# Will this change to a Trainium2 kernel pass its check?

The kernel runs 3 model parts in a row (olmo, olmoed, whisper) on the 8 cores of one Trainium2 chip. It is written with Tile and Bass and kept as a source tree under src/, which a build step joins into one file. The check builds it, runs it in the instruction-level simulator with the race detector on, and compares the outputs with a reference. The source before the change passes.

## The change

~~~diff
--- a/src/olmo/ffn.py
+++ b/src/olmo/ffn.py
@@ -50,8 +50,10 @@
     for q in range(FT // 2):
         for n in range(4):
             down_sum(k, ps[n], i, n, range(2 * q, 2 * q + 2))
+        yield
     for n in range(4):
         down_copy(k, ps[n], i, n, copies[n])
+    yield
 def down_units(k, i, banks, copies):
     def half(n, h):
         k.fill.flush()
--- a/src/olmo/loads.py
+++ b/src/olmo/loads.py
@@ -31,7 +31,8 @@
     for lo, hi in zip(cuts, cuts[1:]):
         for j in range(2):
             t = k.tile(f"w{'gu'[j]}{lo}", [P, hi - lo, 2, F], area="gate_up")
-            k.gu_loads.append(Load((t, views[j][:, lo:hi, :, :])))
+            parts = ((t, t[:, r - lo], views[j][:, r]) for r in range(lo, hi))
+            k.gu_loads.append(Load(*parts, piece=2048))
             for r in range(lo, hi):
                 k.wgu[j, r], k.wgu_tile[j, r] = t[:, r - lo, :, :], t
     k.wd = [k.tile(f"wd{q}", [P, 2, D], area="down") for q in range(4)]
--- a/src/olmo/stages.py
+++ b/src/olmo/stages.py
@@ -66,18 +66,21 @@
     values(k, 0)
     for h in range(H):
         probabilities(k, 0, h)
-    query_or_key(k, "k", 1, range(13, KT))
     probs_T(k, 0)
     send_mix(k, 0)
+    query_or_key(k, "k", 1, range(13, KT))
     send_statistics(k, 1)
     k.stream(k.gu_loads[2:4], behind=k.ex.let_go(k.mixT[0][0:1, 0, 0:1]), depth=DEPTH)
-    late_constants(k)
     values(k, 1)
-def second_attention(k):
+def output_projection(k):
     act, dve = copies(k, "AD")
+    k.x2T = [k.tile(f"x2T{i}", [P, KT, P], area="over", at=4 * i) for i in range(NT)]
+    o_project(k, 0)
+    k.stream([*k.gu_loads[4:], *k.down_loads], behind=k.ex.let_go(k.ys[0][0:1, 0:1]), depth=DEPTH)
     qk_scales(k, 1)
     kh, qh = scale_keys(k, 1), scale_queries(k, 1)
     open_scores(k, 1)
+    x_part(k, 0)
     heads_T(k, kh, k.kT, 1, 3, dve)
     heads_T(k, qh, k.qT, 1, 0, act)
     scores(k, 1)
@@ -85,54 +88,53 @@
     for h in range(H):
         maxima(k, 1, h)
         exps(k, 1, h)
-def output_projection(k):
-    k.x2T = [k.tile(f"x2T{i}", [P, KT, P], area="over", at=4 * i) for i in range(NT)]
-    o_project(k, 0)
+    keep_warm_in(k, 4, k.x2ps[0, 0][:])
     for h in range(H):
         probabilities(k, 1, h)
     probs_T(k, 1)
     send_mix(k, 1)
-    x_part(k, 0)
-    k.stream([*k.gu_loads[4:], *k.down_loads], behind=k.ex.let_go(k.ys[0][0:1, 0:1]), depth=DEPTH)
-    keep_warm_in(k, 6, k.x2ps[0, 0][:])
+    late_constants(k)
 def hidden(k):
     y_norm(k, 0)
     y_part(k, 0)
     gate_up_open(k, 0)
-    gate_up(k, 0, range(0, 3))
+    gate_up(k, 0, range(0, 9))
     o_project(k, 1)
     load_own_rows(k)
-    gate_up(k, 0, range(3, 4))
+    gate_up(k, 0, range(9, 11))
     x_part(k, 1)
-    gate_up(k, 0, range(4, 9))
-    y_norm(k, 1)
-    y_part(k, 1)
-    gate_up_open(k, 1)
-    for t in range(9, 14):
-        gate_up(k, 0, (t,))
-        gate_up(k, 1, (t - 9,))
+    gate_up(k, 0, range(11, 14))
     k.nc.scalar.preload_act_table_set("silu_and_others")
     finish_hidden(k, 0, range(14, KT))
     k.nc.scalar.preload_act_table_set("natural_log_exp_and_others")
     for i in range(NT):
         k.ex.send(k.y_own[i][:], k.ys[i][:], "part0", rearrange="R (S t) c -> S (t R) c")
-    gate_up(k, 1, (5,))
 def first_sums(k):
     k.tile("late", [P, 4, CW], F32, area="over", at=24)
     k.part = [[k.tile(f"part{i}_{n}", [P, 512], area="over", at=12 + 4 * i + n) for n in range(4)] for i in range(NT)]
-    down_by_arrival(k, 0, (0, 1, 2, 3), copies(k, "ADAD"))
+    down = down_by_arrival(k, 0, (0, 1, 2, 3), copies(k, "ADAD"))
+    for _ in range(2):
+        next(down)
+    y_norm(k, 1)
+    y_part(k, 1)
+    gate_up_open(k, 1)
+    gate_up(k, 1, (0,))
+    next(down)
+    gate_up(k, 1, (1,))
+    next(down)
+    next(down)
     k.ex.arrive("part0")
     return k.ex.let_go(*(t[0:1, 0:1] for t in k.part[0]))
 def first_rows(k, next_x):
-    gate_up(k, 1, range(6, 10))
+    gate_up(k, 1, range(2, 6))
     square_rows(k, fold_partials(k, 0, 1), 0)
     own_sums(k, 0, 0)
     own_rows(k, 0)
-    gate_up(k, 1, (10,))
+    gate_up(k, 1, (6,))
     norm_and_add(k, 0, 2, k.tile("rows0", [P, CW])[:])
     rows_to_all(k, k.rows0[:], next_x)
     sent = k.ex.let_go(k.rows0[0:1, 0:1])
-    gate_up(k, 1, range(11, 14))
+    gate_up(k, 1, range(7, 14))
     k.nc.scalar.preload_act_table_set("silu_and_others")
     finish_hidden(k, 1, range(14, KT))
     k.nc.scalar.preload_act_table_set("natural_log_exp_and_others")
--- a/src/olmoed/attention.py
+++ b/src/olmoed/attention.py
@@ -17,7 +17,7 @@
     sum_squares(k, k.st[:, i : i + 1], k.ps_qk[i][:], k.tile(f"st_junk{i}", [T, DC], F32, "early")[:], k.rstd[:])
 def send_row_sums(k):
     ps, mine = k.turn([2, T]), k.tile("st_mine", [2, T], F32, "early")
-    send_sums(k, ps[:], mine[:], k.st[:], k.st_every[:], "sums")
+    return send_sums(k, ps[:], mine[:], k.st[:], k.st_every[:], "sums")
 def turn_heads(k, i):
     tmp = [k.tile(f"rot_{m}", TURNS, F32, "junk", at=n) for n, m in enumerate("ab")]
     k.qk[i] = k.tile(f"qk{i}", TURNS, area="early")
--- a/src/olmoed/loads.py
+++ b/src/olmoed/loads.py
@@ -15,32 +15,37 @@
         *((k.gqk_row, k.gqk_row[:, i], as_row(ins[g])) for i, g in enumerate(("g_qn", "g_kn"))),
         (k.g_m_rows, ins["g_m"].rearrange("(n a j f) -> a n j f", n=8, a=16, j=8)),
     )
+def blocks(t, src):
+    return Load(*((t, t[:, b], block) for b, block in enumerate(src)))
 def gate_up_loads(k, c, names, experts=range(XC)):
     loads = []
     for n in names:
         for e in experts:
             at = 8 * e + 32 * (n == "w_up")
             src = k.ins[n][e].rearrange("(c i p j) f -> c i p j f", c=2, i=4, j=2)
-            for i in range(4):
-                t = k.w[n, e, c, i] = k.tile(f"{n}{e}_{c}{i}", [128, 2, F], area=f"gu{c}", at=at + 2 * i)
-                loads.append(Load((t, src[c, i])))
+            for h in range(2):
+                t = k.tile(f"{n}{e}_{c}{h}", [128, 2, 2, F], area=f"gu{c}", at=at + 4 * h)
+                loads.append(blocks(t, [src[c, 2 * h + i] for i in range(2)]))
+                for i in range(2):
+                    k.w[n, e, c, 2 * h + i] = t[:, i]
     return loads
 def down_loads(k):
     loads = []
     for x in range(XT):
         src = k.ins["w_down"][x].rearrange("(h p j) f -> h p j f", h=2, j=2)
-        for h in range(2):
-            t = k.tile(f"wd{x}_{h}", [128, 2, DT], area="gu0", at=4 * x + 2 * h)
-            loads.append(Load((t, src[h])))
-            for j in range(2):
-                k.wd[x, 2 * h + j] = t[:, j]
+        for hs in [(0, 1)] if x < XT - 1 else [(0,), (1,)]:
+            t = k.tile(f"wd{x}_{hs[0]}", [128, len(hs), 2, DT], area="gu0", at=4 * x + 2 * hs[0])
+            loads.append(blocks(t, [src[h] for h in hs]))
+            for h in hs:
+                for j in range(2):
+                    k.wd[x, 2 * h + j] = t[:, h - hs[0], j]
     return loads
 def head_loads(k, name):
     src, w, loads = k.ins[name].rearrange("(b p i) n -> b p i n", b=4, i=4), [], []
-    for b in range(4):
-        t = k.tile(f"{name}_{b}", [128, 4, DC], area="attn")
-        loads.append(Load((t, src[b])))
-        w += [t[:, i] for i in range(4)]
+    for h in range(2):
+        t = k.tile(f"{name}_{h}", [128, 2, 4, DC], area="attn")
+        loads.append(blocks(t, [src[2 * h + b] for b in range(2)]))
+        w += [t[:, b, i] for b in range(2) for i in range(4)]
     setattr(k, name, w)
     return loads
 def out_loads(k):
--- a/src/olmoed/stages.py
+++ b/src/olmoed/stages.py
@@ -6,7 +6,7 @@
 from src.olmoed.config import DC, F, T
 from src.olmoed.constants import own_tokens, spread_expert_gain, spread_gates, spread_input_gain
 from src.olmoed.experts import exchange_hidden, gate_up_half, gather_tokens, hidden, token_rms
-from src.olmoed.loads import down_loads
+from src.olmoed.loads import down_loads, expert_loads
 from src.olmoed.outproj import send_partial_rows, send_residual_rows
 from src.olmoed.qkv import input_rms, project, transpose_x
 from src.olmoed.routing import assign_slots, count_tokens, slot_scales, slots_on_partitions
@@ -24,7 +24,8 @@
     for i, w in enumerate((k.w_q, k.w_k)):
         project(k, k.ps_qk[i][:], w)
         row_sum(k, i)
-    send_row_sums(k)
+    sent = send_row_sums(k)
+    k.stream(expert_loads(k), behind=sent)
     for i in range(2):
         turn_heads(k, i)
     project(k, k.ps_v[:], k.w_v)
--- a/src/schedule.py
+++ b/src/schedule.py
@@ -25,16 +25,15 @@
         olmo_stages.start(olmo)
         olmo_stages.queries_and_keys(olmo)
         olmo_stages.attention(olmo)
-        olmo_stages.second_attention(olmo)
         olmo_stages.output_projection(olmo)
         olmoed_constants(olmoed)
         olmoed.stream([olmoed_loads.small_load(olmoed)])
         olmo_stages.hidden(olmo)
         sent = olmo_stages.first_sums(olmo)
         loads = olmoed_loads.attention_loads(olmoed)
-        olmoed.stream(loads[:5], behind=sent)
+        olmoed.stream(loads[:2], behind=sent)
         sent = olmo_stages.first_rows(olmo, olmoed.x)
-        olmoed.stream(loads[5:] + olmoed_loads.expert_loads(olmoed), behind=sent)
+        olmoed.stream(loads[2:], behind=sent)
         olmoed.fill = olmo.fill
         olmoed_plan.receive(olmoed, olmo)
         olmoed_stages.prepare(olmoed)
~~~

## Review

Nothing has been printed yet besides the change itself. Which files does src/ hold, so that the stages, the loads and the memory areas that the change touches can be opened one by one?

~~~text
$ wc -l src/*
     1 src/NAME
   206 src/build.py
    54 src/common/arena.py
    33 src/common/constants.py
    88 src/common/exchange.py
    13 src/common/handover.py
    20 src/common/isa.py
    12 src/common/norms.py
    43 src/common/order.py
    27 src/common/place.py
    36 src/common/products.py
    35 src/common/program.py
    28 src/common/rope.py
    27 src/common/route.py
    14 src/common/softmax.py
    42 src/common/stream.py
    24 src/main.py
    54 src/olmo/attention.py
    19 src/olmo/config.py
    28 src/olmo/constants.py
    65 src/olmo/ffn.py
    19 src/olmo/final.py
    42 src/olmo/loads.py
    51 src/olmo/oproj.py
    43 src/olmo/plan.py
    42 src/olmo/qkv.py
   147 src/olmo/stages.py
    59 src/olmoed/attention.py
    24 src/olmoed/config.py
    36 src/olmoed/constants.py
    57 src/olmoed/down.py
    61 src/olmoed/experts.py
    54 src/olmoed/loads.py
    14 src/olmoed/outproj.py
    69 src/olmoed/overflow.py
    33 src/olmoed/plan.py
    16 src/olmoed/qkv.py
    44 src/olmoed/routing.py
    60 src/olmoed/stages.py
    66 src/schedule.py
    19 src/whisper/config.py
   122 src/whisper/cross_attn.py
    76 src/whisper/cross_kv.py
    66 src/whisper/layernorm.py
    40 src/whisper/loads.py
    31 src/whisper/masks.py
    41 src/whisper/mlp.py
    40 src/whisper/plan.py
    84 src/whisper/self_attn.py
    50 src/whisper/stages.py
    41 src/whisper/vectors.py
  2416 total
~~~

The listing shows 51 files, with src/olmo/stages.py at 147 lines as the centre of the change. What do the later olmo stages, lines 81 to 147, do with the tiles, the exchanges and the streams?

~~~text
$ cat -n src/olmo/stages.py | sed -n '81,147p'
81	    heads_T(k, kh, k.kT, 1, 3, dve)
82	    heads_T(k, qh, k.qT, 1, 0, act)
83	    scores(k, 1)
84	    softmax_tiles(k, 1)
85	    for h in range(H):
86	        maxima(k, 1, h)
87	        exps(k, 1, h)
88	def output_projection(k):
89	    k.x2T = [k.tile(f"x2T{i}", [P, KT, P], area="over", at=4 * i) for i in range(NT)]
90	    o_project(k, 0)
91	    for h in range(H):
92	        probabilities(k, 1, h)
93	    probs_T(k, 1)
94	    send_mix(k, 1)
95	    x_part(k, 0)
96	    k.stream([*k.gu_loads[4:], *k.down_loads], behind=k.ex.let_go(k.ys[0][0:1, 0:1]), depth=DEPTH)
97	    keep_warm_in(k, 6, k.x2ps[0, 0][:])
98	def hidden(k):
99	    y_norm(k, 0)
100	    y_part(k, 0)
101	    gate_up_open(k, 0)
102	    gate_up(k, 0, range(0, 3))
103	    o_project(k, 1)
104	    load_own_rows(k)
105	    gate_up(k, 0, range(3, 4))
106	    x_part(k, 1)
107	    gate_up(k, 0, range(4, 9))
108	    y_norm(k, 1)
109	    y_part(k, 1)
110	    gate_up_open(k, 1)
111	    for t in range(9, 14):
112	        gate_up(k, 0, (t,))
113	        gate_up(k, 1, (t - 9,))
114	    k.nc.scalar.preload_act_table_set("silu_and_others")
115	    finish_hidden(k, 0, range(14, KT))
116	    k.nc.scalar.preload_act_table_set("natural_log_exp_and_others")
117	    for i in range(NT):
118	        k.ex.send(k.y_own[i][:], k.ys[i][:], "part0", rearrange="R (S t) c -> S (t R) c")
119	    gate_up(k, 1, (5,))
120	def first_sums(k):
121	    k.tile("late", [P, 4, CW], F32, area="over", at=24)
122	    k.part = [[k.tile(f"part{i}_{n}", [P, 512], area="over", at=12 + 4 * i + n) for n in range(4)] for i in range(NT)]
123	    down_by_arrival(k, 0, (0, 1, 2, 3), copies(k, "ADAD"))
124	    k.ex.arrive("part0")
125	    return k.ex.let_go(*(t[0:1, 0:1] for t in k.part[0]))
126	def first_rows(k, next_x):
127	    gate_up(k, 1, range(6, 10))
128	    square_rows(k, fold_partials(k, 0, 1), 0)
129	    own_sums(k, 0, 0)
130	    own_rows(k, 0)
131	    gate_up(k, 1, (10,))
132	    norm_and_add(k, 0, 2, k.tile("rows0", [P, CW])[:])
133	    rows_to_all(k, k.rows0[:], next_x)
134	    sent = k.ex.let_go(k.rows0[0:1, 0:1])
135	    gate_up(k, 1, range(11, 14))
136	    k.nc.scalar.preload_act_table_set("silu_and_others")
137	    finish_hidden(k, 1, range(14, KT))
138	    k.nc.scalar.preload_act_table_set("natural_log_exp_and_others")
139	    down_units(k, 1, (6, 7), copies(k, "ADAD"))
140	    return sent
141	def last_rows(k):
142	    k.ex.arrive("part1")
143	    own_sums(k, 1, 5)
144	    own_rows(k, 1)
145	    square_rows(k, fold_partials(k, 1, 5), 1)
146	    norm_and_add(k, 1, 5, k.out_all[:, 0, :])
147	    k.ex.to_rank0(k.out_all, "rows1")
~~~

Lines 88 to 119 show y_norm and y_part of row tile 1 before the sends at line 118, while the change moves them after. Which tiles and banks do o_project, x_part, y_norm and y_part make, read and release?

~~~text
$ cat -n src/olmo/oproj.py | sed -n '1,51p'
1	from src.common.isa import AF, ALU, AX, BF, CORES, F32, P
2	from src.common.norms import inv_rms
3	from src.common.products import copies, identity_products
4	from src.olmo.config import CW, D, EPS, H, KT, YC, YW
5	def o_project(k, i):
6	    nc = k.nc
7	    ps = [k.bank(4 * i + b, [P, P], F32, "y") for b in (3, 0)]
8	    for t in range(KT):
9	        for c in range(2):
10	            mix, weight = k.mix_all[i][:, t // H, t % H, :], k.wo[:, t, c * P : (c + 1) * P]
11	            nc.tensor.matmul(ps[c][:], mix, weight, start=t == 0, stop=t == KT - 1)
12	    ys = k.tile(f"ysend{i}", [P, YW], F32)
13	    yb = ys[:, 0:YC].bitcast(BF)
14	    junk = k.tile("junk", [P, P])
15	    for c in range(2):
16	        nc.scalar.activation(junk[:], ps[c][:], AF.Square, accum_out=ys[:, YC + c : YC + c + 1])
17	        d = slice((1 - c) * P, (2 - c) * P)
18	        nc.vector.tensor_tensor(out=yb[:, d], in0=ps[1 - c][:], in1=k.ga[:, d], op=ALU.mult)
19	    k.ys[i] = ys
20	    k.ex.swap(k.y_all[i][:], ys[:], f"y{i}", repeat="R p c -> S p R c")
21	def blocks(src, q):
22	    return [src(r)[:, i::2] for r, i in (divmod(4 * q + j, 2) for j in range(4))]
23	def x_part(k, i):
24	    for q, b in enumerate((1, 2, 3, 0)):
25	        ps = k.x2ps[i, q] = k.bank(4 * i + b, [P, 4, P], F32, "x2")
26	        identity_products(k, ps, blocks(lambda r: k.x[i][:, r * CW : (r + 1) * CW], q), last=False)
27	def y_norm(k, i):
28	    v, ya = k.nc.vector, k.y_all[i]
29	    st = k.tile(f"n2_{i}", [P, 2], F32)
30	    v.tensor_reduce(out=st[:, 0:1], in_=ya[:, :, YC:YW], axis=AX.XY, op=ALU.add)
31	    inv_rms(k, st[:, 1:2], st[:, 0:1], EPS, 1.0 / D)
32	    yn = k.yn[i] = k.tile(f"yn{i}", [P, CORES, CW], area="over", at=12 + 4 * i)
33	    for q in range(4):
34	        rr = slice(2 * q, 2 * q + 2)
35	        v.tensor_scalar(out=yn[:, rr, :], in0=ya[:, rr, 0:YC].bitcast(BF), scalar1=st[:, 1:2], scalar2=None, op0=ALU.mult)
36	def y_part(k, i):
37	    for q, copy in enumerate(copies(k, "AADD")):
38	        ps = k.x2ps[i, q]
39	        identity_products(k, ps, blocks(lambda r: k.yn[i][:, r, :], q), first=False)
40	        copy(k.x2T[i][:, 4 * q : 4 * q + 4], ps[:])
41	def own_sums(k, i, bank):
42	    ps = k.own_ss[i] = k.bank(bank, [P, 1], F32, "oss")
43	    for c in range(YC, YW):
44	        k.nc.tensor.matmul(ps[:], k.blk[:], k.y_own[i][:, c : c + 1], start=c == YC, stop=c == YW - 1)
45	def own_rows(k, i):
46	    yo = k.y_own[i]
47	    ss = k.tile(f"oss{i}", [P, 1], F32)
48	    inv_rms(k, ss[:], k.own_ss[i][:], EPS, 1.0 / D)
49	    k.nc.vector.scalar_tensor_tensor(
50	        out=k.late[:, i, :], in0=yo[:, 0:YC].bitcast(BF), scalar=ss[:], in1=k.xown[:, i, :], op0=ALU.mult, op1=ALU.add
51	    )
~~~

Which banks do gate_up, finish_hidden, down_by_arrival and down_units use, and what does down_by_arrival yield around?

~~~text
$ cat -n src/olmo/ffn.py | sed -n '1,65p'
1	from src.common.isa import AF, ALU, F32, P
2	from src.common.order import Pipeline
3	from src.common.products import contract
4	from src.olmo.config import FT, KT
5	from src.olmo.plan import GU_BANKS
6	def gate_up_open(k, i):
7	    k.gu[i] = [k.bank(b, [P, 2, 2, P], F32, f"gu{i}") for b in GU_BANKS[i]]
8	    k.gu_fresh |= {(i, b) for b in range(FT // 2)}
9	def gate_up(k, i, ts):
10	    for t in ts:
11	        for m in range(FT):
12	            for j in range(2):
13	                gate_up_step(k, i, j, t, m)
14	def gate_up_step(k, i, j, t, m):
15	    b, h = divmod(m, 2)
16	    fresh = (i, b) in k.gu_fresh
17	    k.gu_fresh.discard((i, b))
18	    weight, out = k.wgu[j, t // 2][:, t % 2, m * P : (m + 1) * P], k.gu[i][b][:, j, h]
19	    return k.nc.tensor.matmul(out, weight, k.x2T[i][:, t], start=fresh, stop=t == KT - 1, skip_group_check=True)
20	def finish_hidden(k, i, ts):
21	    nc = k.nc
22	    k.hT[i] = [k.tile(f"hT{i}_{b}", [P, 2, P], area="over", at=8 + 2 * i + b / 2) for b in range(FT // 2)]
23	    sg = [k.tile(f"sg{j}", [P, 2, P], F32) for j in range(2)]
24	    weights = list({id(w): w for w in (k.wgu_tile[j, t // 2] for t in ts for j in range(2))}.values())
25	    with Pipeline(k, f"gu{i}", "summed", "gated", "ready") as p:
26	        for b, ps in enumerate(k.gu[i]):
27	            last = b == FT // 2 - 1
28	            for h in range(2):
29	                for t in ts:
30	                    for j in range(2):
31	                        mm = gate_up_step(k, i, j, t, 2 * b + h)
32	            p.signal("summed", mm, [*weights, k.x2T[i]] if last else ())
33	            p.wait(nc.scalar, "summed")
34	            if b >= 2:
35	                p.wait(nc.scalar, "ready", b - 1)
36	            p.signal("gated", nc.scalar.activation(sg[b % 2][:], ps[:, 0], AF.Silu))
37	            p.wait(nc.vector, "gated")
38	            out = nc.vector.tensor_tensor(out=k.hT[i][b][:], in0=ps[:, 1], in1=sg[b % 2][:], op=ALU.mult)
39	            p.signal("ready", out, [k.hT[i][b], ps, *(sg if last else ())])
40	        p.wait(nc.gpsimd, "summed", 1)
41	def down_sum(k, ps, i, n, ms):
42	    hidden = lambda m: k.hT[i][m // 2][:, m % 2]
43	    weight = lambda m: k.wd[m // 2][:, m % 2, 512 * n : 512 * (n + 1)]
44	    contract(k, ps[:], hidden, weight, ms, ms[0] == 0, ms[-1] == FT - 1)
45	def down_copy(k, ps, i, n, copy):
46	    copy(k.part[i][n][:], ps[:])
47	    k.ex.send(k.part_all[i][:, 512 * n : 512 * (n + 1)], k.part[i][n][:], f"part{i}", rearrange="R (S t) f -> S (R t) f")
48	def down_by_arrival(k, i, banks, copies):
49	    ps = [k.bank(b, [P, 512], F32, "dn") for b in banks]
50	    for q in range(FT // 2):
51	        for n in range(4):
52	            down_sum(k, ps[n], i, n, range(2 * q, 2 * q + 2))
53	    for n in range(4):
54	        down_copy(k, ps[n], i, n, copies[n])
55	def down_units(k, i, banks, copies):
56	    def half(n, h):
57	        k.fill.flush()
58	        if h == 0:
59	            k.dn = k.bank(banks[n % 2], [P, 512], F32, "dn")
60	        down_sum(k, k.dn, i, n, range(4 * h, 4 * h + 4))
61	        if h == 1:
62	            k.fill.later(down_copy, k, k.dn, i, n, copies[n])
63	    for n in range(4):
64	        for h in range(2):
65	            k.fill.add(half, n, h)
~~~

Which banks do the attention functions open, and which of those now overlap with o_project and x_part?

~~~text
$ cat -n src/olmo/attention.py | sed -n '1,54p'
1	from src.common.isa import AF, ALU, BF, F32, P
2	from src.common.norms import inv_rms
3	from src.common.products import contract, copies, transposed
4	from src.common.softmax import exponents, normalize, row_max
5	from src.olmo.config import CW, D, E, EPS, H, SM_SCALE, tokens
6	def qk_scales(k, i):
7	    ps, rsc = k.bank(4 * i, [P, 2], F32, "tot"), k.tile(f"rsc{i}", [P, 2], F32)
8	    k.nc.tensor.matmul(ps[:], k.ssq_all[i][:], k.sel2[:], start=True, stop=True)
9	    inv_rms(k, rsc[:], ps[:], EPS, 1.0 / D)
10	    k.rsc[i] = rsc
11	def scale_queries(k, i):
12	    qh = k.tile(f"qh{i}", [P, CW], area="attn")
13	    k.nc.scalar.activation(qh[:], k.turned["q", i][:].rearrange("p n e -> p (n e)"), AF.Copy, scale=k.rsc[i][:, 0:1])
14	    return qh
15	def scale_keys(k, i):
16	    kh = k.tile(f"kh{i}", [P, CW], area="attn")
17	    src = k.turned["k", i][:].rearrange("p n e -> p (n e)")
18	    eng = (k.nc.vector, k.nc.gpsimd)[i]
19	    eng.tensor_scalar(out=kh[:], in0=src, scalar1=k.rsc[i][:, 1:2], scalar2=SM_SCALE, op0=ALU.mult, op1=ALU.mult)
20	    return kh
21	def heads_T(k, src, dst, i, bank, copy):
22	    ps = k.bank(4 * i + bank, [P, H, P], BF, "ht")
23	    transposed(k, dst[:, :, tokens(i)], ps, [src[:, h * E : (h + 1) * E] for h in range(H)], copy)
24	def open_scores(k, i):
25	    k.sc[i] = [k.bank(4 * i + 1 + h, [P, (i + 1) * P], F32, "sc") for h in range(H)]
26	    for ps in k.sc[i]:
27	        k.nc.tensor.matmul(ps[:, i * P :], k.c.ident[:], k.c.causal[:], start=True, stop=False, skip_group_check=True)
28	def scores(k, i):
29	    for h, ps in enumerate(k.sc[i]):
30	        k.nc.tensor.matmul(ps[:], k.qT[:, h, tokens(i)], k.kT[:, h, 0 : (i + 1) * P], start=False, stop=True, skip_group_check=True)
31	def softmax_tiles(k, i):
32	    k.sm[i] = k.tile(f"sm{i}", [P, 8], F32)
33	    k.pr[i] = k.tile(f"prob{i}", [P, H, (i + 1) * P], F32, area="attn")
34	    k.pn[i] = k.tile(f"probn{i}", [P, H, (i + 1) * P], area="attn")
35	def maxima(k, i, h):
36	    row_max(k, k.sm[i][:, h : h + 1], k.sc[i][h][:])
37	def exps(k, i, h):
38	    exponents(k, k.pr[i][:, h, :], k.sc[i][h][:], k.sm[i][:, h : h + 1], k.sm[i][:, 2 + h : 3 + h])
39	def probabilities(k, i, h):
40	    st, eng = k.sm[i], k.nc.gpsimd if (i, h) == (0, 0) else k.nc.vector
41	    normalize(k, k.pn[i][:, h, :], k.pr[i][:, h, :], st[:, 2 + h : 3 + h], st[:, 4 + h : 5 + h], eng)
42	def probs_T(k, i):
43	    n = i + 1
44	    k.pts[i] = [k.tile(f"pts{i}{h}", [P, n, P], area="attn") for h in range(H)]
45	    for h, t in enumerate(k.pts[i]):
46	        ps = k.bank(4 * i + (3, 0)[h], [P, n, P], BF, "pt")
47	        transposed(k, t[:], ps, [k.pn[i][:, h, tokens(r)] for r in range(n)], k.nc.vector.tensor_copy)
48	def send_mix(k, i):
49	    mt = k.mixT[i] = k.tile(f"mixT{i}", [P, H, P], area="attn")
50	    for h, copy in enumerate(copies(k, "AD")):
51	        ps = k.bank(4 * i + 1 + h, [P, P], F32, "mx")
52	        contract(k, ps[:], lambda r: k.v[r][:, h * E : (h + 1) * E], lambda r: k.pts[i][h][:, r, :], range(i + 1))
53	        copy(mt[:, h, :], ps[:])
54	    k.ex.swap(k.mix_all[i][:], mt[:], f"mix{i}", repeat="R p h t -> S p R h t")
~~~

How are tiles, banks, areas and their offsets placed, and when is a place given back?

~~~text
$ cat -n src/common/arena.py | sed -n '1,54p'
1	from itertools import combinations, cycle
2	from typing import NamedTuple
3	from concourse import mybir
4	from src.common.isa import BF, F32, PSUM
5	KIB = 1024
6	ZONES = {"low": (0, 64), "mid": (64, 32), "high": (96, 32), "turn": (128, 32), "const": (160, 8), "rest": (168, 39.75)}
7	BANK_BYTES = 2048
8	class Span(NamedTuple):
9	    zone: str
10	    lo: float = 0
11	    size: float | None = None
12	    over: tuple = ()
13	    def range(self):
14	        start, whole = ZONES[self.zone]
15	        first = int((start + self.lo) * KIB)
16	        return first, first + int((whole - self.lo if self.size is None else self.size) * KIB)
17	def check_areas(layer, spans):
18	    for m, n in combinations(spans, 2):
19	        (a, b), (c, d) = spans[m].range(), spans[n].range()
20	        assert b <= c or d <= a or m in spans[n].over or n in spans[m].over, f"{layer}: areas {m} and {n} share bytes"
21	class Area:
22	    def __init__(self, pool, name, span):
23	        self.pool, self.name, self.places = pool, name, {}
24	        self.lo, self.hi = span.range()
25	        self.next = self.lo
26	    def tile(self, name, shape, dtype=BF, at=None):
27	        size = mybir.dt.size(dtype)
28	        for n in shape[1:]:
29	            size *= n
30	        size = -(-size // 32) * 32
31	        if at is not None:
32	            offset = self.lo + int(at * KIB)
33	        else:
34	            offset, room = self.places.setdefault(name, (self.next, size))
35	            assert size <= room, f"{name}: the first tile of this name was smaller"
36	            self.next = max(self.next, offset + room)
37	        assert self.lo <= offset and offset + size <= self.hi, f"{name}: area {self.name} is {offset + size - self.hi} bytes too small"
38	        return self.pool.tile(shape, dtype, name=name, tag=f"{name}_{offset}", offset=offset)
39	class Arena:
40	    def __init__(self, tc, stack):
41	        self.sbuf = stack.enter_context(tc.tile_pool(name="arena", bufs=1))
42	        self.psum = stack.enter_context(tc.tile_pool(name="banks", bufs=1, space=PSUM))
43	    def areas(self, layer, spans):
44	        check_areas(layer, spans)
45	        return {name: Area(self.sbuf, f"{layer}.{name}", span) for name, span in spans.items()}
46	    def bank(self, i, shape, dtype=F32, name="ps"):
47	        return self.psum.tile(shape, dtype, name=f"{name}_b{i}", tag=f"{name}_b{i}", offset=BANK_BYTES * i)
48	class Banks:
49	    def __init__(self, arena, names, turn):
50	        self.arena, self.names, self.turn = arena, names, cycle(turn)
51	    def tile(self, at, shape, dtype=F32, name="ps"):
52	        return self.arena.bank(self.names.get(at, at), shape, dtype, name)
53	    def next(self, shape, dtype=F32):
54	        return self.arena.bank(next(self.turn), shape, dtype)
~~~

Where do the areas over, attn, gate_up and down of the olmo layer lie, and what are DEPTH, GU_BANKS and the semaphore reuse?

~~~text
$ cat -n src/olmo/plan.py | sed -n '1,43p'
1	from src.common.arena import Span
2	from src.common.exchange import Phase
3	from src.common.isa import BF, CORES, F32, P
4	from src.olmo.config import CW, H, YW
5	AREAS = {
6	    "gate_up": Span("low"),
7	    "attn": Span("mid", 0, 12),
8	    "down": Span("mid", over=("attn",)),
9	    "x": Span("high", 0, 8),
10	    "xT": Span("high", 8, 8),
11	    "rope": Span("high", 16, 14),
12	    "rows": Span("high", 30, 2),
13	    "over": Span("turn"),
14	    "const": Span("const", 4.5, 1.25),
15	    "recv": Span("rest", 4, 18.5),
16	    "small": Span("rest", 30),
17	}
18	GU_BANKS = ((0, 1, 2, 3), (4, 5, 6, 7))
19	PHASE = Phase(
20	    "recv",
21	    {
22	        "y_all0": ([P, CORES, YW], F32),
23	        "y_all1": ([P, CORES, YW], F32),
24	        "y_own0": ([P, YW], F32),
25	        "y_own1": ([P, YW], F32),
26	        "ssq_all0": ([2 * CORES, P], F32),
27	        "ssq_all1": ([2 * CORES, P], F32),
28	        "mix_all0": ([P, CORES, H, P],),
29	        "mix_all1": ([P, CORES, H, P],),
30	    },
31	    sets=("ssq0", "ssq1", "mix0", "mix1"),
32	    reuse={
33	        "y0": "ssq0", "sums": "ssq0", "rows1": "ssq0", "y1": "ssq1", "part1": "ssq1",
34	        "part0": "mix0", "parts": "mix0", "hidden": "mix0", "x": "mix1", "x2": "mix1",
35	    },
36	)
37	def flat(t):
38	    t = t[:].rearrange("p r c -> p (r c)").bitcast(BF) if len(t.shape) == 3 else t[:].rearrange("p r h t -> p (r h t)")
39	    return t[:, 0 : CORES * CW]
40	def receive_again(k):
41	    k.part_all = [flat(k.mix_all0), flat(k.y_all0)]
42	    k.out_all = k.mix_all1[:].rearrange("p r h t -> p r (h t)")
43	DEPTH = 4
~~~

Which loads make up gu_loads, down_loads and own rows, with which tiles and pieces?

~~~text
$ cat -n src/olmo/loads.py | sed -n '1,42p'
1	from src.common.isa import P
2	from src.common.place import own
3	from src.common.rope import angle_load
4	from src.common.stream import Load, as_row
5	from src.olmo.config import CW, D, E, F, KT, NT, TOK
6	from src.olmo.plan import DEPTH
7	def gain_load(k):
8	    k.tile("gain_row", [1, 3, CW], area="rows")
9	    k.tile("gm8", [8, CW])
10	    parts = [(k.gain_row, k.gain_row[:, j, :], as_row(k.ins[m])) for j, m in enumerate(("g_qn", "g_kn", "g_a2"))]
11	    return Load(*parts, (k.gm8, k.ins["g_m2"].rearrange("(b c) -> b c", b=8)), queue=k.nc.scalar)
12	def first_loads(k):
13	    k.x = [k.tile(f"x{i}", [P, D], area="x") for i in range(NT)]
14	    x_loads = [Load((t, k.ins["x"][i * P : (i + 1) * P, :])) for i, t in enumerate(k.x)]
15	    k.w, w_loads = {}, []
16	    for n, m in enumerate(("w_q", "w_k", "w_v")):
17	        src, k.w[m] = k.ins[m].rearrange("(h p k) n -> h p k n", p=P, k=8), {}
18	        for h in range(2):
19	            t = k.tile(f"{m}{h}", [P, 8, CW], area="over", at=8 * n + 4 * h)
20	            w_loads.append(Load((t, src[h])))
21	            k.w[m] |= {8 * h + j: t[:, j, :] for j in range(8)}
22	    small = [gain_load(k), angle_load(k, "over", NT, at=24)]
23	    k.stream([x_loads[0], *small, *w_loads[:4], x_loads[1]], depth=DEPTH + len(small))
24	    return w_loads[4:]
25	def o_loads(k):
26	    return [Load((k.tile("wo", [P, KT, CW], area="over", at=24), k.ins["w_o"].rearrange("(h e) n -> e h n", e=E)))]
27	def ffn_loads(k):
28	    k.wgu, k.wgu_tile, k.gu_loads = {}, {}, []
29	    views = [k.ins[m].rearrange("(r p i) n -> p r i n", p=P, i=2) for m in ("w_gate", "w_up")]
30	    cuts = (0, 1, 2, 3, 4, 5, 6, 8)
31	    for lo, hi in zip(cuts, cuts[1:]):
32	        for j in range(2):
33	            t = k.tile(f"w{'gu'[j]}{lo}", [P, hi - lo, 2, F], area="gate_up")
34	            k.gu_loads.append(Load((t, views[j][:, lo:hi, :, :])))
35	            for r in range(lo, hi):
36	                k.wgu[j, r], k.wgu_tile[j, r] = t[:, r - lo, :, :], t
37	    k.wd = [k.tile(f"wd{q}", [P, 2, D], area="down") for q in range(4)]
38	    src = k.ins["w_down"].rearrange("(k p) n -> p k n", p=P)
39	    k.down_loads = [Load(*((t, t[:, j], src[:, 2 * q + j, :]) for j in range(2)), piece=2048) for q, t in enumerate(k.wd)]
40	def load_own_rows(k):
41	    rows = k.ins["x"].rearrange("(i r) d -> r i d", i=NT)[own(k, TOK), :, :]
42	    k.stream.now(k.tile("xown", [P, NT, CW])[:], rows.rearrange("t i (b c) -> (t b) i c", b=8), k.nc.scalar)
~~~

Hazards to close: yn1 sits at over 16 KiB and part1_0 at 12 + 4 + 0 = 16 KiB, and first_sums line 122 now makes part1 before y_norm makes yn1; gu1 banks 4 to 7; bank 4i+b reuse. The rule for overlapping tiles is still open. Do the Tile pages of docs/ hold sentences on a pool.tile with an offset and on when a tile counts as released?

~~~text
$ grep -rnE '(pool\.tile|tile).*(offset=|released|last use|last access)|Deadlock detected|DeadlockException' docs
(library or docs, not printed)
~~~

The grep in docs/ pointed to docs/trainium-docs/programming-models/02-tile.md, section Tile offsets, with line 48 on the first write and line 62 on the case of one instruction whose input tile and output tile share bytes. What does the first write of an overlapping tile wait for, and does allocation or first write fix the order?

~~~text
$ cat -n docs/trainium-docs/programming-models/02-tile.md | sed -n '40,72p'
(library or docs, not printed)
~~~

Lines 48 to 62 answer that the first write orders overlapping tiles, not the allocation; that closes yn1 before part1, as part1 is first written in down_copy. It opens the stream of down_loads: wd0 and wd1 cover mid 0 to 16 KiB, attn is mid 0 to 12, and kh1, prob1 and mixT1 are now first written after it in source order. May the scheduler swap them?

~~~text
$ cat -n docs/trainium-docs/programming-models/02-tile.md | sed -n '150,229p'
(library or docs, not printed)
~~~

Whether the scheduler may swap source order is asked beside this. Does src/ set a manual schedule or priorities, and where are tile_critical sections and the tile context opened?

~~~text
$ grep -rnE 'manual_schedule|priority|TileContext|tile_critical|ordered|def keep_warm|start=|DEPTH|area=None|def tile|def send_sums' src
src/olmoed/down.py:8:    add_to(k, ps_y, k.half_ident[:], k.x2_cols, start=True)
src/olmoed/down.py:45:        nc.tensor.matmul(ps[:, i], lhsT=rows[s, i], rhs=k.put[s, TEAM - 1], start=True, stop=True)
src/olmoed/down.py:52:    k.nc.tensor.matmul(ps[s, :], lhsT=hid, rhs=k.wd[XC * r + x, i], start=(i == 0), stop=(i == 3))
src/olmoed/down.py:55:def add_to(k, ps_y, lhsT, rhs, start=False, stop=False):
src/olmoed/down.py:57:        k.nc.tensor.matmul(ps_y[n][:], lhsT=lhsT, rhs=rhs[:, HALF * n : HALF * (n + 1)], start=start, stop=stop)
src/olmoed/experts.py:9:    return k.nc.tensor.matmul(ps, lhsT=k.x2[:, 256 * b + j : 256 * (b + 1) : 2], rhs=rhs, start=True, stop=True)
src/olmoed/experts.py:43:                start=(c == 0 and j == 0), stop=(c == 1 and j == 7),
src/olmoed/routing.py:9:    nc.tensor.matmul(ps[:], lhsT=k.before[:], rhs=mask[:], start=True, stop=True)
src/olmoed/routing.py:29:    nc.tensor.matmul(ps[:], lhsT=k.c.ones[0:16, 0:1], rhs=mask[:], start=True, stop=True)
src/olmoed/routing.py:39:    nc.tensor.matmul(ps[:], lhsT=k.take_f[:], rhs=cols[:], start=True, stop=True)
src/olmoed/attention.py:34:        k.nc.tensor.matmul(k.ps_s[:, h], lhsT=qkT[:, h], rhs=qkT[:, HL + h], start=True, stop=True)
src/olmoed/attention.py:37:    k.nc.tensor.matmul(ps[:, 0:T], lhsT=k.all_k[:], rhs=k.st_every[:], start=True, stop=True)
src/olmoed/attention.py:38:    k.nc.tensor.matmul(ps[:, T : T + 1], lhsT=k.st_every[:], rhs=k.statsel[:, 0:1], start=True, stop=True)
src/olmoed/attention.py:58:        k.nc.tensor.matmul(ps[:, h], lhsT=k.v[:, h], rhs=pT[:, h], start=True, stop=True)
src/main.py:17:def tile_stack_olmo_olmoed_whisper_kernel(tc, ins, outs):
src/main.py:23:        with tc.manual_schedule():
src/whisper/cross_attn.py:15:        nc.tensor.matmul(qps[:, T * p:T * p + T], bias, k.c.ones[0:1, 0:T], start=(p == 0), stop=False, skip_group_check=True)
src/whisper/cross_attn.py:19:            nc.tensor.matmul(out, weight, hT[:, i, :], start=False, stop=(n == KT - 1), skip_group_check=True)
src/whisper/cross_attn.py:34:                nc.tensor.matmul(S[s][:, n, 0:384], k.QBf[rows, at:at + 128], KTp[rows, p, 384 * n:384 * n + 384], start=True, stop=True)
src/whisper/cross_attn.py:53:    k.nc.tensor.matmul(ps[:, 0:480], k.c.ones[0:T, :], d[:].rearrange("q h t -> q (h t)"), start=True, stop=True)
src/whisper/cross_attn.py:64:        nc.tensor.matmul(st[:, 0:480], k.c.ones[0:T, :], dg, start=True, stop=False)
src/whisper/cross_attn.py:67:            nc.tensor.matmul(st[:, cols], KTp[:, p, 128 * t:128 * t + 128], q, start=False, stop=(p == 2))
src/whisper/cross_attn.py:73:                             start=(t == 0 and h == 0), stop=(t == NKT - 1 and h == GH - 1), skip_group_check=True)
src/whisper/cross_attn.py:114:    nc.tensor.matmul(y, k.c.ident[0:T, :], k.x1b[:], start=False, stop=False)
src/whisper/cross_kv.py:42:            nc.tensor.matmul(ps[:, 0:384], weight, self.memT[:, i, frames], start=(i == 0), stop=(i == KT - 1))
src/whisper/cross_kv.py:55:                nc.tensor.matmul(out, k.w_ck[:, i, 256:320], frames, start=(i == 0), stop=(i == KT - 1))
src/whisper/mlp.py:27:            nc.tensor.matmul(ups, weight, hT[:, i, :], start=opens, stop=(n == KT - 1), skip_group_check=True)
src/whisper/mlp.py:38:                k.nc.tensor.matmul(ps[:], hid[:, T * j:T * j + 128], weights[j][:, 4 * q:4 * q + 4, h, :], start=(j == 0), stop=(j == 4))
src/whisper/self_attn.py:16:            nc.tensor.matmul(ps[:, p, :], k.row[n][:, at:at + 128], k.c.ones[0:1, 0:t], start=True, stop=False)
src/whisper/self_attn.py:41:    nc.tensor.matmul(s5[:], ident[0:HALF, 0:HALF], bcast_lead(k.maskq[:], GH), start=True, stop=False)
src/whisper/self_attn.py:44:        nc.tensor.matmul(s5[:, h, :], QB[:, p, s, :], kT[:, p, :], start=False, stop=(h == GH - 1))
src/whisper/self_attn.py:52:    nc.tensor.matmul(t5.rearrange("k (h q) -> k h q", h=GH), ident[0:T, 0:T], bcast_lead(k.maskk[:], GH), start=True, stop=False)
src/whisper/self_attn.py:55:        nc.tensor.matmul(t5[:, 2 * HALF * p:min(2 * HALF * (p + 1), tq)], kT[:, p, :], q, start=False, stop=False)
src/whisper/self_attn.py:56:    nc.tensor.matmul(t5, ones[0:HALF, 0:T], diag[:].rearrange("q h t -> q (h t)"), start=False, stop=True)
src/whisper/self_attn.py:63:            nc.tensor.matmul(dst[lo:lo + 64 * n, h // 2, :], src(h, n), pT[:, h, :], start=True, stop=True)
src/whisper/self_attn.py:77:    nc.tensor.matmul(y, k.c.ident[0:T, :], k.x_own[:], start=False, stop=False)
src/common/products.py:5:        k.nc.tensor.matmul(out, lhsT(i), rhs(i), start=first and n == 0, stop=last and n == len(steps) - 1, **how)
src/common/products.py:22:        k.nc.tensor.matmul(ps[:, j], block, k.c.ident[:], start=first and j == 0, stop=last, skip_group_check=True)
src/common/products.py:23:def row_on_all(k, ps, row, start=True, stop=True):
src/common/products.py:24:    k.nc.tensor.matmul(ps, k.c.ones[0:1, :], row, start=start, stop=stop)
(71 lines in all)
~~~

Lines 182 to 208 of 02-tile.md show that each engine keeps the written order, and src/main.py line 23 opens manual_schedule() for all; engines interleave as the scheduler chooses. The section is written ahead of kh1 and prob1. Does the build refuse the order in which the down stream stands ahead of kh1 and prob1?

## Verdict

1. The change writes the stream of gu_loads[4:] and down_loads right behind o_project(0). Before, it stood behind send_mix(1), after the last write of attn tiles.
2. Area down is mid 0 to 32 KiB, attn is mid 0 to 12 and may overlap (src/olmo/plan.py lines 7 and 8). Each wd tile is 2 x 2048 x 2 bytes = 8 KiB, so wd0 and wd1 cover attn.
3. Now kh1, qh1, prob1, probn1, pts1 and mixT1 are first written after the stream. Tile gives bytes by first write (02-tile.md line 48), and src/main.py line 23 keeps the written order per engine.
4. wd waits for kT, last used in scores(1). scores(1) reads what heads_T copies from kh1 and qh1, and both are attn tiles first written behind the stream. If they wait for wd, that is a cycle. Whether they could be placed first is not settled; likely not.
5. yn1 against part1 at over 16 KiB: closed, part1 is first written in down_copy, after yn1's reads.
6. Banks: row tile 0 uses 0 to 3, row tile 1 uses 4 to 7; gate_up_open(1) follows the copies of x2ps[1]. Closed.
7. mix0 for part0: the order of exchanges is unchanged in src/olmo/stages.py.
8. Open: the moved expert loads and the counts of pieces. They weigh less.

Forecast: deadlock.

## The check

~~~text
tile_stack_olmo_olmoed_whisper.py: 49 modules, 2270 lines
E   concourse.bass_interp.DeadlockException: Deadlock detected!
E   Tile wd0_318 (needed by I-4828, InstRemoteWaitInc from src/common/stream.py:25) is waiting for a slot of tag 'wd0_65536' of pool 'arena' (bufs=1); live tiles on the bytes of that tag's free slots: kT_209, qT_208.
E   If tiles on the same bytes must be live at the same time, give one of them other bytes, for example with offset= or a larger ring window.
Core 0 deadlocked waiting for tile slot wd0_318 (space=SB, bytes=1048576, tag=Some("wd0_65536_arena_95")) in I-4828
(cores stuck: [0]; every core's waits and its program are in check.log)
1 failed
~~~

## Finding the cause

The build refused the kernel: wd0_318 waits in I-4828 from src/common/stream.py line 25, with kT_209 and qT_208 live. What does check.log show each engine waiting for, and does it name a wait on the bytes of wd0 or on a release of kT?

~~~text
$ grep -rnE 'waiting|Waiting|wd0|kT_209|kh1|prob1|blocked|heads' check.log
2:Core 0, ins I-4829, InstRemoteWaitInc from src/common/stream.py:25 deadlocked waiting for instruction I-4828, InstRemoteWaitInc from src/common/stream.py:25 to start in instruction I-4829
3:Core 0, ins I-4830, InstRemoteWaitInc from src/common/stream.py:25 deadlocked waiting for instruction I-4829, InstRemoteWaitInc from src/common/stream.py:25 to start in instruction I-4830
4:Core 0, ins I-4831, InstRemoteWaitInc from src/common/stream.py:25 deadlocked waiting for instruction I-4830, InstRemoteWaitInc from src/common/stream.py:25 to start in instruction I-4831
5:Core 0, ins I-4832, InstNoOp from src/common/stream.py:25 deadlocked waiting for instruction I-4830, InstRemoteWaitInc from src/common/stream.py:25 to start in instruction I-4832
6:Core 0, ins I-4832, InstNoOp from src/common/stream.py:25 deadlocked waiting for instruction I-4829, InstRemoteWaitInc from src/common/stream.py:25 to start in instruction I-4832
7:Core 0, ins I-4832, InstNoOp from src/common/stream.py:25 deadlocked waiting for instruction I-4831, InstRemoteWaitInc from src/common/stream.py:25 to start in instruction I-4832
8:Core 0, ins I-4832, InstNoOp from src/common/stream.py:25 deadlocked waiting for instruction I-4828, InstRemoteWaitInc from src/common/stream.py:25 to start in instruction I-4832
9:Core 0, ins I-617, BassTileCriticalSection from src/common/stream.py:25 deadlocked waiting for instruction I-4830, InstRemoteWaitInc from src/common/stream.py:25 to start in instruction I-617
10:Core 0, ins I-617, BassTileCriticalSection from src/common/stream.py:25 deadlocked waiting for instruction I-4832, InstNoOp from src/common/stream.py:25 to start in instruction I-617
11:Core 0, ins I-617, BassTileCriticalSection from src/common/stream.py:25 deadlocked waiting for instruction I-4829, InstRemoteWaitInc from src/common/stream.py:25 to start in instruction I-617
12:Core 0, ins I-617, BassTileCriticalSection from src/common/stream.py:25 deadlocked waiting for instruction I-4831, InstRemoteWaitInc from src/common/stream.py:25 to start in instruction I-617
13:Core 0, ins I-617, BassTileCriticalSection from src/common/stream.py:25 deadlocked waiting for instruction I-4828, InstRemoteWaitInc from src/common/stream.py:25 to start in instruction I-617
14:Core 0, ins I-652, InstRemoteWaitInc from src/common/stream.py:25 deadlocked waiting for instruction I-617, BassTileCriticalSection from src/common/stream.py:25 to start in instruction I-652
15:Core 0, ins I-653, InstRemoteWaitInc from src/common/stream.py:25 deadlocked waiting for instruction I-617, BassTileCriticalSection from src/common/stream.py:25 to start in instruction I-653
16:Core 0, ins I-653, InstRemoteWaitInc from src/common/stream.py:25 deadlocked waiting for instruction I-652, InstRemoteWaitInc from src/common/stream.py:25 to start in instruction I-653
[cut]
~~~

The printed lines of check.log name the section I-617 and its lane waits I-4828 to I-4831, which have not started; they do not show what holds kT. What do the instructions of src/olmo/attention.py and src/common/softmax.py wait for?

~~~text
$ grep -rnE 'from src/(olmo/(attention|oproj|qkv)|common/softmax).py:[0-9]+ deadlocked' check.log
68:Core 0, ins I-672, InstTensorScalarPtr from src/olmo/attention.py:19 deadlocked waiting for instruction I-4828, InstRemoteWaitInc from src/common/stream.py:25 to start in instruction I-672
69:Core 0, ins I-674, InstActivation from src/olmo/attention.py:13 deadlocked waiting for instruction I-4828, InstRemoteWaitInc from src/common/stream.py:25 to start in instruction I-674
82:Core 0, ins I-707, InstMatmult from src/olmo/attention.py:30 deadlocked waiting for instruction I-702, InstTensorCopy from src/common/products.py:19 to complete in instruction I-707
83:Core 0, ins I-707, InstMatmult from src/olmo/attention.py:30 deadlocked waiting for instruction I-706, InstTensorCopy from src/common/products.py:19 to complete in instruction I-707
84:Core 0, ins I-707, InstMatmult from src/olmo/attention.py:30 deadlocked waiting for instruction I-705, InstMatmult from src/common/products.py:16 to start in instruction I-707
85:Core 0, ins I-708, InstMatmult from src/olmo/attention.py:30 deadlocked waiting for instruction I-702, InstTensorCopy from src/common/products.py:19 to complete in instruction I-708
86:Core 0, ins I-708, InstMatmult from src/olmo/attention.py:30 deadlocked waiting for instruction I-706, InstTensorCopy from src/common/products.py:19 to complete in instruction I-708
87:Core 0, ins I-708, InstMatmult from src/olmo/attention.py:30 deadlocked waiting for instruction I-707, InstMatmult from src/olmo/attention.py:30 to start in instruction I-708
88:Core 0, ins I-712, InstTensorReduce from src/common/softmax.py:3 deadlocked waiting for instruction I-707, InstMatmult from src/olmo/attention.py:30 to complete in instruction I-712
89:Core 0, ins I-712, InstTensorReduce from src/common/softmax.py:3 deadlocked waiting for instruction I-702, InstTensorCopy from src/common/products.py:19 to start in instruction I-712
90:Core 0, ins I-713, InstActivation from src/common/softmax.py:6 deadlocked waiting for instruction I-712, InstTensorReduce from src/common/softmax.py:3 to complete in instruction I-713
91:Core 0, ins I-713, InstActivation from src/common/softmax.py:6 deadlocked waiting for instruction I-706, InstTensorCopy from src/common/products.py:19 to start in instruction I-713
92:Core 0, ins I-713, InstActivation from src/common/softmax.py:6 deadlocked waiting for instruction I-4828, InstRemoteWaitInc from src/common/stream.py:25 to start in instruction I-713
93:Core 0, ins I-713, InstActivation from src/common/softmax.py:6 deadlocked waiting for instruction I-4829, InstRemoteWaitInc from src/common/stream.py:25 to start in instruction I-713
94:Core 0, ins I-714, InstTensorReduce from src/common/softmax.py:3 deadlocked waiting for instruction I-708, InstMatmult from src/olmo/attention.py:30 to complete in instruction I-714
95:Core 0, ins I-714, InstTensorReduce from src/common/softmax.py:3 deadlocked waiting for instruction I-712, InstTensorReduce from src/common/softmax.py:3 to start in instruction I-714
[cut]
~~~

What the attention instructions wait for is asked beside this. Which instructions, other than those of the streams, wait for a tile, a slot or the section I-617?

~~~text
$ grep -rnE '^Core 0, ins I-[0-9]+, [A-Za-z]+ from src/(olmo|common/(exchange|products|norms|rope)).* for instruction I-(617|4828|4829|4830|4831|4832),|waiting for tile slot|waiting for a slot' check.log
68:Core 0, ins I-672, InstTensorScalarPtr from src/olmo/attention.py:19 deadlocked waiting for instruction I-4828, InstRemoteWaitInc from src/common/stream.py:25 to start in instruction I-672
69:Core 0, ins I-674, InstActivation from src/olmo/attention.py:13 deadlocked waiting for instruction I-4828, InstRemoteWaitInc from src/common/stream.py:25 to start in instruction I-674
120:Core 0, ins I-729, InstTensorCopy from src/common/products.py:19 deadlocked waiting for instruction I-4829, InstRemoteWaitInc from src/common/stream.py:25 to start in instruction I-729
128:Core 0, ins I-733, InstTensorCopy from src/common/products.py:19 deadlocked waiting for instruction I-4829, InstRemoteWaitInc from src/common/stream.py:25 to start in instruction I-733
135:Core 0, ins I-738, InstTensorCopy from src/olmo/attention.py:53 deadlocked waiting for instruction I-4829, InstRemoteWaitInc from src/common/stream.py:25 to start in instruction I-738
143:Core 0, ins I-742, InstTensorCopy from src/olmo/attention.py:53 deadlocked waiting for instruction I-4829, InstRemoteWaitInc from src/common/stream.py:25 to start in instruction I-742
23126:Core 0 deadlocked waiting for tile slot wd0_318 (space=SB, bytes=1048576, tag=Some("wd0_65536_arena_95")) in instruction I-4828
26259:E   Tile wd0_318 (needed by I-4828, InstRemoteWaitInc from src/common/stream.py:25) is waiting for a slot of tag 'wd0_65536' of pool 'arena' (bufs=1); live tiles on the bytes of that tag's free slots: kT_209, qT_208.
~~~

The waits on the section I-617 are asked beside this. How do the changed lines of src/olmo/stages.py now stand around the stream?

~~~text
$ cat -n src/olmo/stages.py | sed -n '52,112p'
52	def attention(k):
53	    act, dve = copies(k, "AD")
54	    qk_scales(k, 0)
55	    kh, qh = scale_keys(k, 0), scale_queries(k, 0)
56	    open_scores(k, 0)
57	    query_or_key(k, "k", 1, range(8, 13))
58	    heads_T(k, kh, k.kT, 0, 3, dve)
59	    heads_T(k, qh, k.qT, 0, 0, act)
60	    scores(k, 0)
61	    softmax_tiles(k, 0)
62	    for h in range(H):
63	        maxima(k, 0, h)
64	    for h in range(H):
65	        exps(k, 0, h)
66	    values(k, 0)
67	    for h in range(H):
68	        probabilities(k, 0, h)
69	    probs_T(k, 0)
70	    send_mix(k, 0)
71	    query_or_key(k, "k", 1, range(13, KT))
72	    send_statistics(k, 1)
73	    k.stream(k.gu_loads[2:4], behind=k.ex.let_go(k.mixT[0][0:1, 0, 0:1]), depth=DEPTH)
74	    values(k, 1)
75	def output_projection(k):
76	    act, dve = copies(k, "AD")
77	    k.x2T = [k.tile(f"x2T{i}", [P, KT, P], area="over", at=4 * i) for i in range(NT)]
78	    o_project(k, 0)
79	    k.stream([*k.gu_loads[4:], *k.down_loads], behind=k.ex.let_go(k.ys[0][0:1, 0:1]), depth=DEPTH)
80	    qk_scales(k, 1)
81	    kh, qh = scale_keys(k, 1), scale_queries(k, 1)
82	    open_scores(k, 1)
83	    x_part(k, 0)
84	    heads_T(k, kh, k.kT, 1, 3, dve)
85	    heads_T(k, qh, k.qT, 1, 0, act)
86	    scores(k, 1)
87	    softmax_tiles(k, 1)
88	    for h in range(H):
89	        maxima(k, 1, h)
90	        exps(k, 1, h)
91	    keep_warm_in(k, 4, k.x2ps[0, 0][:])
92	    for h in range(H):
93	        probabilities(k, 1, h)
94	    probs_T(k, 1)
95	    send_mix(k, 1)
96	    late_constants(k)
97	def hidden(k):
98	    y_norm(k, 0)
99	    y_part(k, 0)
100	    gate_up_open(k, 0)
101	    gate_up(k, 0, range(0, 9))
102	    o_project(k, 1)
103	    load_own_rows(k)
104	    gate_up(k, 0, range(9, 11))
105	    x_part(k, 1)
106	    gate_up(k, 0, range(11, 14))
107	    k.nc.scalar.preload_act_table_set("silu_and_others")
108	    finish_hidden(k, 0, range(14, KT))
109	    k.nc.scalar.preload_act_table_set("natural_log_exp_and_others")
110	    for i in range(NT):
111	        k.ex.send(k.y_own[i][:], k.ys[i][:], "part0", rearrange="R (S t) c -> S (t R) c")
112	def first_sums(k):
~~~

The lines of check.log answer the question: I-672 and I-674 (attention.py lines 19 and 13) wait for I-4828 to start, and scores at line 30 waits for the head copies I-702 and I-706, so kT and qT stay live. Does a stream of down_loads of its own, behind send_mix(k, 1), break that circle?

The message names wd0, wanted by I-4828, with kT and qT live on its bytes. Area down (mid 0 to 32 KiB) lies over attn (mid 0 to 12). The change moved the stream with down_loads to src/olmo/stages.py line 79, ahead of scale_keys, scale_queries and the rest of the attention of row tile 1. In check.log I-672 and I-674, the writes of kh1 and qh1, wait for I-4828 of the section to start, since their bytes go to wd0 first by written order. I-707 and I-708, the score products, wait behind the head copies I-702 and I-706 made from kh1 and qh1. These products are the last readers of kT and qT in the written order, so wd0 never gets its slot.

~~~diff
--- a/src/olmo/stages.py
+++ b/src/olmo/stages.py
@@ -76,7 +76,7 @@
     act, dve = copies(k, "AD")
     k.x2T = [k.tile(f"x2T{i}", [P, KT, P], area="over", at=4 * i) for i in range(NT)]
     o_project(k, 0)
-    k.stream([*k.gu_loads[4:], *k.down_loads], behind=k.ex.let_go(k.ys[0][0:1, 0:1]), depth=DEPTH)
+    k.stream(k.gu_loads[4:], behind=k.ex.let_go(k.ys[0][0:1, 0:1]), depth=DEPTH)
     qk_scales(k, 1)
     kh, qh = scale_keys(k, 1), scale_queries(k, 1)
     open_scores(k, 1)
@@ -93,6 +93,7 @@
         probabilities(k, 1, h)
     probs_T(k, 1)
     send_mix(k, 1)
+    k.stream(k.down_loads, depth=DEPTH)
     late_constants(k)
 def hidden(k):
     y_norm(k, 0)
~~~

The build likely no longer stops on wd0, since each attn tile is written ahead of the down stream, and the gate and up weights still load early. The check likely passes; the expert loads of olmoed remain the part most likely to fail.

~~~text
tile_stack_olmo_olmoed_whisper.py: 49 modules, 2271 lines
Relative error of output 0 in the simulator: 4.606e-03
Relative error of output 1 in the simulator: 5.824e-03
Relative error of output 2 in the simulator: 6.945e-03
1 passed
~~~

The fix was run again with one part left out at a time (lines of the changed kernel):
- src/olmo/stages.py:79: needed; without it: E   concourse.bass_interp.DeadlockException: Deadlock detected!
- src/olmo/stages.py:96: needed; without it: E   AssertionError: Releasing unallocated Tile BassTileRelease(name='I-5091', opcode='TileRelease', engine=EngineType.SP, debug=OpDebugInfo(op_name=None, tensorizer_id=None, filename='

## Why

The change moved the stream with down_loads in src/olmo/stages.py ahead of the second row tile's attention, and area down lies over area attn. In check.log the writes of kh1 and qh1 (I-672, I-674) wait for the stream's I-4828 to start. I-4828 waits for the slot of wd0, on whose bytes kT and qT are live. The score products I-707 and I-708 read both and wait for the head copies I-702 and I-706, made from kh1 and qh1, which closes the circle. With only down_loads moved behind send_mix(k, 1), the check passed; with the patch's change at line 79 left out, a deadlock was reported again.

In these runs a deadlock was reported with the down stream written ahead of the second row tile's attn writes, and the check passed with it written behind them.

Read before the verdict: src/olmo/stages.py:81-147, src/olmo/oproj.py:1-51, src/olmo/ffn.py:1-65, src/olmo/attention.py:1-54, src/common/arena.py:1-54, src/olmo/plan.py:1-43, src/olmo/loads.py:1-42, docs/trainium-docs/programming-models/02-tile.md:40-72, docs/trainium-docs/programming-models/02-tile.md:150-229.
